# Will this change to a Trainium2 kernel pass its check?

The kernel runs 3 model parts in a row (bertl, olmo1, exaone) on the 8 cores of one Trainium2 chip. It is written with Tile and Bass and kept as a source tree under src/, which a build step joins into one file. The check builds it, runs it in the instruction-level simulator with the race detector on, and compares the outputs with a reference. The source before the change passes.

## The change

~~~diff
--- /dev/null
+++ b/src/common/first.py
@@ -0,0 +1,21 @@
+from concourse import mybir
+from concourse.replica_groups import get_cc_xor_peer_info
+from src.common.base import CORES
+def to_first(k, cc, i, recv, sends):
+    for arm in k.tc.SwitchCoreId([mybir.EngineType.Pool], n=128):
+        rank = arm.logical % CORES
+        if rank:
+            peer = get_cc_xor_peer_info(arm.logical, rank)
+            for dst, src in sends(rank):
+                cc.remote_dma(dst, src, remote_sem=cc.sems[i], pid=peer.peer_pid, routing_id=peer.peer_routing_id, dma_engine_mask=peer.peer_dma_mask)
+        else:
+            cc.wait_entry_barrier(synchronizes=[])
+            masks = [get_cc_xor_peer_info(arm.logical ^ r, r).peer_dma_mask for r in range(1, CORES)]
+            total = sum(mask.bit_count() * len(sends(r + 1)) for r, mask in enumerate(masks))
+            cc.wait_inc(cc.sems[i], total, acquire=[recv])
+class Stores:
+    def __init__(self, k):
+        self.k, self.pid = k, k.nc.sync.partition_id()
+    def put(self, out, src):
+        self.k.nc.sync.dma_start(out=out, in_=src, cond=self.pid == 0)
+
--- a/src/olmo1/plan.py
+++ b/src/olmo1/plan.py
@@ -31,6 +31,7 @@
             (f"o_ht{n}", (173 + i) * KB, (P, 512), BF, "o_out", "o_ffnA"),
             (f"o_hg{n}", (176 + 8 * i) * KB, (P, 8, 512), BF, "o_out", "o_ffnA" if n == "A" else "o_upB"),
             (f"o_st{n}", 205 * KB + 832 + 64 * i, (P, 12), F32, "o_out", "o_out"),
+            (f"o_all{n}", (51 + 8 * i) * KB, (P, 8, 512), BF, "e_out", "end"),
             (f"o_y1{n}", (164 + i) * KB, (P, 512), BF, "o_close" + n, "end"),
         ]
     for i in range(2):
--- a/src/schedule.py
+++ b/src/schedule.py
@@ -3,7 +3,8 @@
 from src.bertl.config import GROUPS
 from src.common import consts
 from src.common.base import BF
-from src.common.exchange import gather, gather_dram, meeting, scatter
+from src.common.exchange import gather, meeting, scatter
+from src.common.first import Stores, to_first
 from src.exaone import attend as e_attend, close as e_close, ffn as e_ffn, keys as e_keys, loads as e_loads, out as e_out
 from src.exaone import plan as e_plan, qkv as e_qkv
 from src.olmo1 import attend as o_attend, close as o_close, enter as o_enter, ffn as o_ffn, fold as o_fold, loads as o_loads, out as o_out
@@ -14,6 +15,7 @@
     for table in (consts.table("start", "end"), b_plan.table(), o_plan.table(), e_plan.table()):
         arena.place(table, LIFE)
 def run(k):
+    k.stores = Stores(k)
     bertl(k)
     olmo1(k)
     group_b(k)
@@ -59,10 +61,10 @@
     t = k.t
     o_loads.gate_up(k, gate=k.pe[0])
     o_qkv.run(k)
-    y0 = [k.nc.dram_tensor(f"y0{n}", [8, 128, w], BF) for n, w in (("A", 512), ("B", 256))]
-    with meeting(k, y0) as m:
+    y0 = {n: k.nc.dram_tensor(f"y0{n}", [8, 128, g.width], BF) for n, g in GROUPS}
+    with meeting(k, list(y0.values()), "first") as m:
         for i, n in enumerate("AB"):
-            gather_dram(m, i, y0[i][:, :, :], t[f"b_y0{n}"][:])
+            to_first(k, m, i, y0[n][:, :, :], lambda r: [(y0[n][r, :, :], t[f"b_y0{n}"][:])])
     o_loads.gain(k)
     o_attend.run(k)
     with meeting(k, [t["o_got0"], t["o_got1"]]) as m:
@@ -77,22 +79,29 @@
     e_loads.attention(k)
     e_loads.past(k, "v")
     o_ffn.gate_up(k, "A", 0, 8)
-    for buf, first, i, w in ((y0[0], 256, 64, 512), (y0[1], 0, 32, 256)):
-        for q in range(1024 // w):
-            k.nc.sync.dma_start(out=k.outs[0][first : first + 8 * i, q * w : (q + 1) * w].rearrange("(r i) c -> r i c", i=i), in_=buf[:, q * i : (q + 1) * i, :])
+    for n, g in GROUPS:
+        store_y0(k, g, 256 if n == "A" else 0, t[f"b_y0{n}"], y0[n])
     with meeting(k, [t["o_yg0"], t["o_yg1"]]) as m:
         for c in range(2):
             o_ffn.down(k, "A", 8 * c, 8 * c + 8)
             scatter(m, c, t[f"o_yg{c}"][:], t[f"o_yp{c}"][:])
+def store_y0(k, g, at, own, others):
+    for q in range(g.parts):
+        part, col = slice(q * g.tok, (q + 1) * g.tok), slice(q * g.width, (q + 1) * g.width)
+        k.stores.put(k.outs[0][at : at + g.tok, col], own[part, :])
+        rest = k.outs[0][at + g.tok : at + 8 * g.tok, col].rearrange("(r i) c -> r i c", i=g.tok)
+        k.stores.put(rest, others[1:8, part, :])
 def send_rows(k, n):
-    y1 = k.nc.dram_tensor(f"y1{n}", [8, 128, 512], BF)
-    with meeting(k, [y1]) as m:
-        gather_dram(m, 0, y1[:, :, :], k.t[f"o_y1{n}"][:])
-    return y1
-def store_rows(k, n, y1):
+    t = k.t
+    with meeting(k, [t[f"o_all{n}"]], "first") as m:
+        to_first(k, m, 0, t[f"o_all{n}"][:], lambda r: [(t[f"o_all{n}"][:, r, :], t[f"o_y1{n}"][:])])
+def store_rows(k, n):
+    t = k.t
     for q in range(4):
-        dst = k.outs[1][:, q * 512 : q * 512 + 512].rearrange("(r n i) c -> n r i c", n=2, i=32)
-        k.nc.sync.dma_start(out=dst["AB".index(n)], in_=y1[:, q * 32 : q * 32 + 32, :])
+        part = slice(32 * q, 32 * q + 32)
+        dst = k.outs[1][:, q * 512 : q * 512 + 512].rearrange("(r n i) c -> n i r c", n=2, i=32)["AB".index(n)]
+        k.stores.put(dst[:, 0, :], t[f"o_y1{n}"][part, :])
+        k.stores.put(dst[:, 1:8, :], t[f"o_all{n}"][part, 1:8, :])
 def group_b(k):
     t = k.t
     e_loads.small(k)
@@ -134,13 +143,13 @@
     with meeting(k, [t["o_yg1"]]) as m:
         o_ffn.down(k, "B", 14, 16)
         scatter(m, 0, t["o_yg1"][:], t["o_yp1"][:])
-    y1a = send_rows(k, "A")
+    send_rows(k, "A")
     e_out.total(k, "m", "e_parts1")
     e_out.add_norm(k, "m", 32)
     o_close.run(k, "B")
-    y1b = send_rows(k, "B")
+    send_rows(k, "B")
     e_close.run(k)
-    store_rows(k, "A", y1a)
-    k.nc.sync.dma_start(out=k.outs[2][:, :], in_=t["e_row"][:].rearrange("i h p c -> i (h p c)"))
-    store_rows(k, "B", y1b)
+    store_rows(k, "A")
+    k.stores.put(k.outs[2][:, :], t["e_row"][:].rearrange("i h p c -> i (h p c)"))
+    store_rows(k, "B")
 
~~~

## Review

The diff replaces gather_dram with to_first inside meeting(k, ..., "first"); src/schedule.py imports meeting from src/common/exchange.py and to_first from the new src/common/first.py. Where are meeting, gather_dram and the barrier helpers defined, and which files use them?

~~~text
$ grep -rnE 'meeting\(|gather_dram|def (gather|scatter)|wait_entry_barrier|wait_inc|cc\.sems|class .*Coll' src
src/schedule.py:6:from src.common.exchange import gather, gather_dram, meeting, scatter
src/schedule.py:32:    with meeting(k, [t["b_got"]]) as m:
src/schedule.py:36:    with meeting(k, [t["b_xgA"], t["b_xgB"]]) as m:
src/schedule.py:45:    with meeting(k, [t[f"b_yg{i}"] for i in range(3)]) as m:
src/schedule.py:53:    with meeting(k, [t["o_ng"]]) as m:
src/schedule.py:63:    with meeting(k, y0) as m:
src/schedule.py:65:            gather_dram(m, i, y0[i][:, :, :], t[f"b_y0{n}"][:])
src/schedule.py:68:    with meeting(k, [t["o_got0"], t["o_got1"]]) as m:
src/schedule.py:72:    with meeting(k, [t["o_hgA"], t["o_hgB"]]) as m:
src/schedule.py:83:    with meeting(k, [t["o_yg0"], t["o_yg1"]]) as m:
src/schedule.py:89:    with meeting(k, [y1]) as m:
src/schedule.py:90:        gather_dram(m, 0, y1[:, :, :], k.t[f"o_y1{n}"][:])
src/schedule.py:101:    with meeting(k, [t["e_xg"]], "e") as m:
src/schedule.py:118:    with meeting(k, [t["e_parts0"]], "e") as m:
src/schedule.py:121:    with meeting(k, [t["o_yg0"]]) as m:
src/schedule.py:131:    with meeting(k, [t["e_parts1"]], "e") as m:
src/schedule.py:134:    with meeting(k, [t["o_yg1"]]) as m:
src/common/exchange.py:4:def meeting(k, recvs, stream=None):
src/common/exchange.py:7:def scatter(cc, i, recv, send):
src/common/exchange.py:8:    n = cc.remote_dma_broadcast_einops(recv, send, remote_sem=cc.sems[i], rearrange="R p S f -> S p R f")
src/common/exchange.py:9:    cc.wait_inc(cc.sems[i], n, acquire=[recv])
src/common/exchange.py:10:def gather(cc, i, recv, send):
src/common/exchange.py:11:    n = cc.remote_dma_broadcast_einops(recv, send, remote_sem=cc.sems[i], repeat="R p f -> S p R f")
src/common/exchange.py:12:    cc.wait_inc(cc.sems[i], n, acquire=[recv])
src/common/exchange.py:13:def gather_dram(cc, i, recv, send):
src/common/exchange.py:14:    n = cc.remote_dma_broadcast_einops(recv, send, remote_sem=cc.sems[i], repeat="R p f -> S R p f")
src/common/exchange.py:15:    cc.wait_inc(cc.sems[i], n, acquire=[recv])
~~~

The result placed meeting, scatter, gather and gather_dram in src/common/exchange.py, with other meetings in src/schedule.py using no stream or stream "e". What does meeting do with the recv list and the stream, that is, what context does it open?

~~~text
$ cat -n src/common/exchange.py | sed -n '1,20p'
1	from contextlib import contextmanager
2	from src.common.base import GROUP
3	@contextmanager
4	def meeting(k, recvs, stream=None):
5	    with k.tc.collective(replica_groups=GROUP, shared_outs=[r[:] for r in recvs], sems=len(recvs), stream=stream) as cc:
6	        yield cc
7	def scatter(cc, i, recv, send):
8	    n = cc.remote_dma_broadcast_einops(recv, send, remote_sem=cc.sems[i], rearrange="R p S f -> S p R f")
9	    cc.wait_inc(cc.sems[i], n, acquire=[recv])
10	def gather(cc, i, recv, send):
11	    n = cc.remote_dma_broadcast_einops(recv, send, remote_sem=cc.sems[i], repeat="R p f -> S p R f")
12	    cc.wait_inc(cc.sems[i], n, acquire=[recv])
13	def gather_dram(cc, i, recv, send):
14	    n = cc.remote_dma_broadcast_einops(recv, send, remote_sem=cc.sems[i], repeat="R p f -> S R p f")
15	    cc.wait_inc(cc.sems[i], n, acquire=[recv])
~~~

Lines 4 to 6 of src/common/exchange.py pass shared_outs, one semaphore per receiver and stream to k.tc.collective. The changed helper calls wait_entry_barrier on rank 0 alone. Where does the library define the collective, its entry barrier, remote_dma and its stream handling?

~~~text
$ grep -rnE 'def (collective|wait_entry_barrier|remote_dma|remote_dma_broadcast_einops|wait_inc|SwitchCoreId|get_cc_xor_peer_info|_?entry_barrier|_?exit_barrier)|class .*Collective|stream: |entry_barrier' lib/concourse
(library or docs, not printed)
~~~

That listing was cut at 40 of 112 lines and did not show the definition of the collective; lib/concourse/kernels/custom_comms/quad_alltoall.py line 736 derives from TileCollectiveContext with an _entry_barrier_wait_once method. Where are TileCollectiveContext and its entry wait, remote_dma and wait_inc defined?

~~~text
$ grep -rnE '^class TileCollectiveContext|def _entry_barrier_wait_once|synchronizes(:|=|\))|def (wait_entry_barrier|wait_inc|remote_dma|collective)\(|stream: Hashable \| None|_collective_streams?\b' lib/concourse/tile.py
(library or docs, not printed)
~~~

The grep pointed in lib/concourse/tile.py to TileCollectiveContext at line 603, wait_inc at 727, remote_dma at 1108, wait_entry_barrier at 1200 and _entry_barrier_wait_once at 1416. Do wait_entry_barrier and the sends beside it wait for the entry barrier?

~~~text
$ cat -n lib/concourse/tile.py | sed -n '1140,1219p'
(library or docs, not printed)
~~~

The same grep also pointed in lib/concourse/tile.py to the collective method at line 2266, which takes the stream. What do its lines say about the reuse of semaphores between meetings on one stream?

~~~text
$ cat -n lib/concourse/tile.py | sed -n '2330,2409p'
(library or docs, not printed)
~~~

In lib/concourse/tile.py remote_dma_fused at 1195 and wait_entry_barrier at 1206 ask _entry_barrier_wait_once for the entry wait; remote_dma at 1108 is unread. The collective docstring at 2363 to 2364 asks for alternate_barrier_sems where a body's sends leave some two cores of a group untied. The hazards are early signals, o_all memory and stores on core 0 alone. Does src set alternation, and what fixes tile lifetimes?

~~~text
$ grep -rnE 'alternate_barrier|k\.outs|\"e_out\"|\(4[3-9] ?\+|\(5[0-9] ?\+|\(6[0-6] ?\+|\b(4[0-9]|5[0-9]|6[0-6]) \* KB|LIFE|partition_id|def place' src
src/bertl/plan.py:19:    rows += [("b_wup", 35 * KB, (P, 8, 512), BF, "start", "b_down"), ("b_wdn", 43 * KB, (P, 4, 1024), BF, "start", "b_down")]
src/bertl/loads.py:15:    t, pid = k.t, k.nc.sync.partition_id()
src/schedule.py:11:LIFE = ["start", "b_flip", "b_qkv", "b_attend", "b_out", "e_keys", "b_up", "b_down", "b_close", "o_enter", "o_qkv", "o_attend", "o_out"]
src/schedule.py:12:LIFE += ["o_ffnA", "o_closeA", "e_qkv", "e_attend", "e_flip", "e_mix", "o_upB", "e_out", "e_norm", "e_ffn", "o_downB", "o_closeB", "e_close", "end"]
src/schedule.py:13:def place(k, arena):
src/schedule.py:15:        arena.place(table, LIFE)
src/schedule.py:82:            k.nc.sync.dma_start(out=k.outs[0][first : first + 8 * i, q * w : (q + 1) * w].rearrange("(r i) c -> r i c", i=i), in_=buf[:, q * i : (q + 1) * i, :])
src/schedule.py:94:        dst = k.outs[1][:, q * 512 : q * 512 + 512].rearrange("(r n i) c -> n r i c", n=2, i=32)
src/schedule.py:144:    k.nc.sync.dma_start(out=k.outs[2][:, :], in_=t["e_row"][:].rearrange("i h p c -> i (h p c)"))
src/common/arena.py:10:    def place(self, table, life):
src/exaone/plan.py:7:    rows += [("e_w", 151 * KB, (P, 16, 384), BF, "o_ffnA", "e_qkv"), ("e_wo", 192 * KB, (P, 2, 2048), BF, "o_ffnA", "e_out")]
src/exaone/plan.py:9:    rows += [("e_wd", 35 * KB, (P, 4, 2048), BF, "e_out", "e_close"), ("e_row", 67 * KB, (16, 2, P, 8), BF, "e_close", "e_close")]
src/exaone/plan.py:18:    rows += [("e_mT", 166 * KB + 864, (P, 2, 16), BF, "e_mix", "e_out")]
src/exaone/plan.py:20:    rows += [("e_part", 173 * KB + 512, (P, 256), BF, "e_out", "e_close"), ("e_sq2", 174 * KB, (P, 256), F32, "e_out", "e_close")]
src/exaone/plan.py:21:    rows += [("e_t", 175 * KB, (P, 256), F32, "e_out", "e_close"), ("e_ss", 205 * KB + 160, (P, 2, 16), F32, "e_out", "e_close")]
src/exaone/plan.py:22:    rows += [("e_parts0", 176 * KB, (P, 8, 256), BF, "e_out", "e_norm"), ("e_parts1", 180 * KB, (P, 8, 256), BF, "e_ffn", "e_close")]
src/build.py:181:    def place(name):
~~~

No src line set alternation; src/exaone/plan.py line 9 ends e_wd (35 KB plus 4*2048*2 bytes, so 16 KB) at 51 KB and starts e_row at 67 KB, which brackets o_all at 51 to 67 KB, while other tables stay unread. What work and meetings stand between the two row sends in src/schedule.py?

~~~text
$ cat -n src/schedule.py | sed -n '86,146p'
86	            scatter(m, c, t[f"o_yg{c}"][:], t[f"o_yp{c}"][:])
87	def send_rows(k, n):
88	    y1 = k.nc.dram_tensor(f"y1{n}", [8, 128, 512], BF)
89	    with meeting(k, [y1]) as m:
90	        gather_dram(m, 0, y1[:, :, :], k.t[f"o_y1{n}"][:])
91	    return y1
92	def store_rows(k, n, y1):
93	    for q in range(4):
94	        dst = k.outs[1][:, q * 512 : q * 512 + 512].rearrange("(r n i) c -> n r i c", n=2, i=32)
95	        k.nc.sync.dma_start(out=dst["AB".index(n)], in_=y1[:, q * 32 : q * 32 + 32, :])
96	def group_b(k):
97	    t = k.t
98	    e_loads.small(k)
99	    o_ffn.gate_up(k, "B", 0, 1)
100	    o_close.run(k, "A")
101	    with meeting(k, [t["e_xg"]], "e") as m:
102	        e_qkv.enter(k)
103	        gather(m, 0, t["e_xg"][:], t["e_xs"][:])
104	    o_ffn.gate_up(k, "B", 1, 3)
105	    e_qkv.run(k)
106	    o_ffn.gate_up(k, "B", 3, 4)
107	    e_attend.turn(k)
108	    o_ffn.gate_up(k, "B", 4, 5)
109	    e_attend.scores(k)
110	    e_loads.tiles(k, "e_wg", "exaone_w_gate")
111	    o_ffn.gate_up(k, "B", 5, 6)
112	    e_attend.flip(k)
113	    o_ffn.gate_up(k, "B", 6, 7)
114	    e_attend.mix(k)
115	    e_loads.tiles(k, "e_wu", "exaone_w_up")
116	    o_ffn.gate_up(k, "B", 7, 8)
117	    e_loads.tiles(k, "e_wd", "exaone_w_down")
118	    with meeting(k, [t["e_parts0"]], "e") as m:
119	        e_out.partial(k, "a", "e_wo", 2, "e_mT")
120	        gather(m, 0, t["e_parts0"][:], t["e_part"][:])
121	    with meeting(k, [t["o_yg0"]]) as m:
122	        o_ffn.down(k, "B", 0, 4)
123	        o_ffn.down(k, "B", 4, 8)
124	        scatter(m, 0, t["o_yg0"][:], t["o_yp0"][:])
125	    e_out.total(k, "a", "e_parts0")
126	    o_ffn.down(k, "B", 8, 10)
127	    e_out.add_norm(k, "a", 16)
128	    o_ffn.down(k, "B", 10, 12)
129	    e_ffn.run(k)
130	    o_ffn.down(k, "B", 12, 14)
131	    with meeting(k, [t["e_parts1"]], "e") as m:
132	        e_out.partial(k, "m", "e_wd", 4, "e_hid")
133	        gather(m, 0, t["e_parts1"][:], t["e_part"][:])
134	    with meeting(k, [t["o_yg1"]]) as m:
135	        o_ffn.down(k, "B", 14, 16)
136	        scatter(m, 0, t["o_yg1"][:], t["o_yp1"][:])
137	    y1a = send_rows(k, "A")
138	    e_out.total(k, "m", "e_parts1")
139	    e_out.add_norm(k, "m", 32)
140	    o_close.run(k, "B")
141	    y1b = send_rows(k, "B")
142	    e_close.run(k)
143	    store_rows(k, "A", y1a)
144	    k.nc.sync.dma_start(out=k.outs[2][:, :], in_=t["e_row"][:].rearrange("i h p c -> i (h p c)"))
145	    store_rows(k, "B", y1b)
~~~

Hazard of shared bytes: the diff adds o_allA and o_allB with life e_out to end, and the earlier grep named src/common/arena.py line 10 as the place method. Does that method refuse overlapping lifetimes?

~~~text
$ cat -n src/common/arena.py | sed -n '1,60p'
1	from src.common.base import BF, F32, P
2	KB = 1024
3	SIZE = 206 * KB
4	class Arena:
5	    def __init__(self, k, stack):
6	        self.k, nc = k, k.nc
7	        stack.enter_context(nc.sbuf_tensor("arena", [P, SIZE // 4], F32))
8	        self.base, self.placed = nc.sbuf_base - SIZE, []
9	        k.bank = [nc.alloc_psum_tensor(f"bank{i}", [P, 512], F32) for i in range(8)]
10	    def place(self, table, life):
11	        for name, at, shape, dtype, first, last in table:
12	            size = (2 if dtype == BF else 4) * _product(shape[1:])
13	            a, b = life.index(first), life.index(last)
14	            assert at % 32 == 0 and at + size <= SIZE and a <= b, name
15	            for other, lo, hi, c, d in self.placed:
16	                assert at >= hi or at + size <= lo or a > d or b < c, f"{name} meets {other}"
17	            self.placed.append((name, at, at + size, a, b))
18	            self.k.t[name] = self.k.nc.alloc_sbuf_tensor_at(name, list(shape), dtype, offset=self.base + at)
19	def _product(shape):
20	    n = 1
21	    for s in shape:
22	        n *= s
23	    return n
~~~

src/common/arena.py lines 15 to 16 assert against tiles that overlap in both bytes and lifetimes. Between the row sends, lines 138 to 140 of src/schedule.py open no meeting; the gather_dram tie is gone. What do docs say about barrier signals that overtake one another?

~~~text
$ grep -rnE 'alternate_barrier|every core .*(tie|tied)|tie every|next barrier|barrier.*(overtak|ahead|before its own|earlier)|entry barrier' docs
(library or docs, not printed)
~~~

The docs lines did not show how overtaking signals are treated. Which library lines check a barrier wait against a later signal, or choose alternation for one-way bodies?

~~~text
$ grep -rnE 'alternate_barrier_sems=|signal(s)? (that )?(counts?|of the next|for the next)|next (entry )?barrier|next occurrence|second signal|(semaphore|sem).{0,30}\b[Rr]ace\b|for_a_body\(' lib/concourse
(library or docs, not printed)
~~~

The grep printed lib/concourse/tile.py line 2571, part of a message about a core that skips the barrier wait and signals the next barrier early; no detector rule for a one-way body appeared. What do the lines around it check, and do they cover cores that wait but are tied to core 0 alone?

~~~text
$ cat -n lib/concourse/tile.py | sed -n '2520,2595p'
(library or docs, not printed)
~~~

Lines 2567 to 2573 of lib/concourse/tile.py guard against arms that skip the entry wait; src/common/first.py has a wait or a transfer in each arm, so that guard likely accepts it, and the lines add no tie between senders. One open question is whether the check reports the early barrier signal on stream "first". The core 0 outputs and the unread plan rows stay open.

## Verdict

1. The change replaces the all-to-all gather_dram of the y0 and y1 rows by one-way sends to rank 0, in meetings on stream "first", and stores outputs only where partition id is 0.
2. Before, src/common/exchange.py lines 13 to 15 made each core wait for the data of its peers, so a core that signalled the next barrier had heard from peers past their own entry wait.
3. Now ranks 1 to 7 wait for the entry barrier, send and go on; only rank 0 waits for data. meeting (lines 4 to 5) passes no alternate_barrier_sems, although the docstring at lib/concourse/tile.py lines 2363 to 2364 asks for it where a body's sends leave some two cores of a group untied.
4. src/schedule.py lines 137 to 141 put no meeting between the A and B row sends. A fast sender can pass barrier A and signal barrier B while a slower core still awaits another core's A signal; the count can be met by the B signal. This risk weighs most and likely fires as a semaphore race.
5. Skipped waits: the assertion at 2567 to 2573 likely passes, since each arm waits.
6. Memory: e_wd ends at 51 KB and e_row starts at 67 KB (src/exaone/plan.py line 9); src/common/arena.py line 16 refuses overlaps of bytes between tiles whose lifetimes overlap. Other rows were unread, so this is open but weighs less.
7. Whether outputs of cores other than 0 are compared was not read; this stays open.

Forecast: semaphore race.

## The check

~~~text
tile_stack_bertl_olmo1_exaone.py: 38 modules, 1478 lines
E   concourse.bass_interp.WorkerRaceCondition: Worker process crashed during simulation: 1 (exit code 1), 2 (exit code 1), 3 (exit code 1), 4 (exit code 1), 5 (exit code 1), 6 (exit code 1), 7 (exit code 1), 8 (exit code 1)
E   Worker 1 raised bass_rust.SemaphoreRace: core 3 (I-4788) increments semaphore 254:monotonic_254 from 32 to 34 and is ordered neither after Pool (I-6817)'s wait for it >= 32 nor after core 0 (I-4472) (incremented it to 18), core 1 (I-4472) (incremented it to 20), core 7 (I-4472) (incremented it to 22), core 5 (I-4472) (incremented it to 24), core 3 (I-4472) (incremented it to 26), core 6 (I-4472) (incremented it to 28), core 2 (I-4472) (incremented it to 30), core 4 (I-4472) (incremented it to 32), which that wait counted: on hardware it may land first and be what that wait saw instead.
E   (The other workers' errors are in this exception's `raised`, and on stderr.)
1 failed
~~~

## Finding the cause

The run raised SemaphoreRace on monotonic_254: core 3's I-4788 raises 32 to 34 and is not ordered after I-6817's wait for 32. Signals of eight cores at 2 each make the rise from 16 to 32. Does check.log show other semaphores or errors from the other workers?

~~~text
$ grep -rnE 'raised bass_rust|SemaphoreRace|RaceCondition|barrier' check.log
30:bass_rust.SemaphoreRace: Pool (I-4476) waits for semaphore $254 monotonic_254 >= 32, which can be met by core 7 (I-4472) (incremented it to 18), core 1 (I-4472) (incremented it to 20), core 0 (I-4472) (incremented it to 22), core 5 (I-4472) (incremented it to 24), core 3 (I-4472) (incremented it to 26), core 6 (I-44
46:bass_rust.SemaphoreRace: core 3 (I-4788) increments semaphore 254:monotonic_254 from 34 to 36 and is ordered neither after Pool (I-4478)'s wait for it >= 32 nor after core 5 (I-4472) (incremented it to 18), core 1 (I-4472) (incremented it to 20), core 7 (I-4472) (incremented it to 22), core 0 (I-4472) (incremented i
62:bass_rust.SemaphoreRace: core 1 (I-4788) increments semaphore 254:monotonic_254 from 34 to 36 and is ordered neither after Pool (I-4483)'s wait for it >= 32 nor after core 3 (I-4472) (incremented it to 18), core 1 (I-4472) (incremented it to 20), core 7 (I-4472) (incremented it to 22), core 0 (I-4472) (incremented i
76:bass_rust.SemaphoreRace: Pool (I-4482) waits for semaphore $254 monotonic_254 >= 32, which can be met by core 1 (I-4472) (incremented it to 18), core 7 (I-4472) (incremented it to 20), core 0 (I-4472) (incremented it to 22), core 5 (I-4472) (incremented it to 24), core 3 (I-4472) (incremented it to 26), core 6 (I-44
90:bass_rust.SemaphoreRace: Pool (I-4477) waits for semaphore $254 monotonic_254 >= 32, which can be met by core 1 (I-4472) (incremented it to 18), core 7 (I-4472) (incremented it to 20), core 0 (I-4472) (incremented it to 22), core 5 (I-4472) (incremented it to 24), core 3 (I-4472) (incremented it to 26), core 6 (I-44
106:bass_rust.SemaphoreRace: core 3 (I-4788) increments semaphore 254:monotonic_254 from 34 to 36 and is ordered neither after Pool (I-4481)'s wait for it >= 32 nor after core 1 (I-4472) (incremented it to 18), core 7 (I-4472) (incremented it to 20), core 0 (I-4472) (incremented it to 22), core 5 (I-4472) (incremented 
122:bass_rust.SemaphoreRace: core 3 (I-4788) increments semaphore 254:monotonic_254 from 32 to 34 and is ordered neither after Pool (I-6817)'s wait for it >= 32 nor after core 0 (I-4472) (incremented it to 18), core 1 (I-4472) (incremented it to 20), core 7 (I-4472) (incremented it to 22), core 5 (I-4472) (incremented 
138:bass_rust.SemaphoreRace: core 3 (I-4788) increments semaphore 254:monotonic_254 from 34 to 36 and is ordered neither after Pool (I-4475)'s wait for it >= 32 nor after core 6 (I-4472) (incremented it to 18), core 1 (I-4472) (incremented it to 20), core 7 (I-4472) (incremented it to 22), core 0 (I-4472) (incremented 
152:E   concourse.bass_interp.WorkerRaceCondition: Worker process crashed during simulation: 1 (exit code 1), 2 (exit code 1), 3 (exit code 1), 4 (exit code 1), 5 (exit code 1), 6 (exit code 1), 7 (exit code 1), 8 (exit code 1)
[cut]
~~~

The earlier reading of lib/concourse/tile.py lines 2365 to 2369 said that flagged collectives on the same groups and stream switch between two semaphore sets, and that the switch is made at trace time. Which lines of that file implement the alternation and key the sets, and do they place any condition on the use?

~~~text
$ grep -rnE 'alternate|_barrier_keys|_barrier_turn|_key_of_signal_order' lib/concourse/tile.py
(library or docs, not printed)
~~~

check.log names monotonic_254 in each printed SemaphoreRace line, at the wait for 32. The grep in lib/concourse/tile.py pointed to lines 2417 to 2419, which flip between two sets of a key, and to line 1998, a message on a stream used both with and without alternation. Does setting alternation on each "first" meeting, and on no other stream, remove the race?

The message names monotonic_254: core 3's I-4788 raises it from 32 to 34, unordered with the wait for 32 at I-6817. Each core's signal adds 2, so 8 signals take the count from 16 to 32; these are likely the entry of send_rows A, and the rise to 34 is likely the entry of send_rows B. The change's to_first makes ranks 1 to 7 send to rank 0 and wait for no peer's data, so a core past barrier A may signal B before a slower core has all A signals. The former gather_dram tied all cores. The change opened these one-way meetings on stream "first" in src/schedule.py, while src/common/exchange.py line 5 still uses a single barrier set.

~~~diff
--- a/src/common/exchange.py
+++ b/src/common/exchange.py
@@ -2,7 +2,7 @@
 from src.common.base import GROUP
 @contextmanager
 def meeting(k, recvs, stream=None):
-    with k.tc.collective(replica_groups=GROUP, shared_outs=[r[:] for r in recvs], sems=len(recvs), stream=stream) as cc:
+    with k.tc.collective(replica_groups=GROUP, shared_outs=[r[:] for r in recvs], sems=len(recvs), stream=stream, alternate_barrier_sems=stream == "first") as cc:
         yield cc
 def scatter(cc, i, recv, send):
     n = cc.remote_dma_broadcast_einops(recv, send, remote_sem=cc.sems[i], rearrange="R p S f -> S p R f")
~~~

The kernel likely passes: the y0 and B meetings take one barrier set and the A meeting the other, so a B signal cannot count for barrier A, and the A entry ties all cores between the two uses of the shared set. Comparison of outputs on cores other than 0 remains the largest doubt.

~~~text
tile_stack_bertl_olmo1_exaone.py: 38 modules, 1478 lines
Relative error of output 0 in the simulator: 4.859e-03
Relative error of output 1 in the simulator: 7.566e-03
Relative error of output 2 in the simulator: 1.094e-02
1 passed
~~~

## Why

In src/common/first.py, ranks 1 to 7 send to rank 0 and only rank 0 calls wait_inc; in the replaced gather_dram every core called it. The changed kernel stopped with SemaphoreRace on monotonic_254: core 3's I-4788 raised it from 32 to 34, not ordered after Pool's wait for 32 (I-6817). By the count, these are likely the entry signal of send_rows B and the entry wait of send_rows A; the messages name no meeting. With alternate_barrier_sems on stream "first" alone, the check passed; no run separates its three meetings, or the one-way sends from the new stream. In these runs, one-way meetings on stream "first" failed with a single barrier set and held with two alternating sets, while all-to-all gathers of the same rows, without a named stream, held with a single set.

Read before the verdict: src/common/exchange.py:1-20, lib/concourse/tile.py:1140-1219, lib/concourse/tile.py:2330-2409, src/schedule.py:86-146, src/common/arena.py:1-60, lib/concourse/tile.py:2520-2595.
